# Will this change to a Trainium2 kernel pass its check?

The kernel runs 3 model parts in a row (gemma270, modernb, openelm) on the 8 cores of one Trainium2 chip. It is written with Tile and Bass and kept as a source tree under src/, which a build step joins into one file. The check builds it, runs it in the instruction-level simulator with the race detector on, and compares the outputs with a reference. The source before the change passes.

## The change

~~~diff
--- a/src/common/stream.py
+++ b/src/common/stream.py
@@ -1,3 +1,4 @@
+from src.common.order import after
 START = 6
 ROW = 640
 class Stream:
@@ -8,11 +9,12 @@
         self.count, self.ring = 0, START
         self.held, self.sent = [], []
         self.waiting, self.live = [], {}
-    def aside(self, queue, name, tile, pieces):
+    def aside(self, queue, name, tile, pieces, behind=()):
         sem = self.core.tc.alloc_semaphore(name)
-        with self.core.tc.tile_critical(name=name, done={(sem, 16 * len(pieces)): [tile]}):
+        with self.core.tc.tile_critical(name=name, done={(sem, 16 * len(pieces)): [tile]}) as section:
             for place, src in pieces:
                 queue.dma_start(out=tile[place] if isinstance(place, tuple) else place, in_=src).then_inc(sem, 16)
+        after(self.core, section, *behind)
     def under_way(self, n):
         self.ring = n
     def into(self, tile, pieces):
--- a/src/gemma270/front.py
+++ b/src/gemma270/front.py
@@ -1,9 +1,9 @@
 from src.common.arena import view
-from src.common.hw import ACT
+from src.common.hw import ACT, ALU
 from src.common.matmul import cols
 from src.common.pipe import Pipe
 from src.gemma270.attend import BANK_KEYS
-from src.gemma270.config import A, B, DIM, EPS, GROUPS, HEAD
+from src.gemma270.config import A, B, DIM, EPS, G_A, G_A2, G_KN, GAINS, HEAD
 from src.gemma270.project import norm_tiles
 from src.gemma270.qkv import KeysValues, Queries, go
 TILES = (0, 1, 2), (3, 4)
@@ -20,7 +20,7 @@
         work = lambda g: [core.tile(f"g.work_{x}{g.tag}") for x in "ab"]
         self.a = KeysValues(pipe, 0, A, at(3), at(4), at(5), at(3, 64), norm_tiles(core, A.size), work(A))
         self.b = KeysValues(pipe, 0, B, at(7), at(6), at(5, 256), at(7, 96), norm_tiles(core, B.size), work(B))
-        both = [core.tile(f"g.work_{x}Q") for x in "ab"]
+        both = [core.tile(f"g0.work_{x}Q") for x in "ab"]
         self.qa = Queries(core, 0, A, [(b[0], 0)], both)
         self.qb = Queries(core, 0, B, [(b[1], 1), (b[2], 2)], both)
         self.x_rows, self.turn_rows, self.ident = (core.tile(t) for t in ("g.x_rows", "g.turn_rows", "ident"))
@@ -45,6 +45,17 @@
             out, src = self.core.tile(name), view(self.banks[2], 4, ROWS)[:, 2 * j : 2 * j + 2, :].rearrange("p s i -> p i s")
             emit = lambda: self.nc.vector.tensor_copy(out[:].rearrange("p (i s) -> p i s", s=2), src)
             self.pipe.dve(emit, writes=[out], banks=[2])
+    def gain_columns(self):
+        out, rows, gains, v = self.banks[7][:, 256 : 256 + GAINS], self.core.tile("gain_rows"), self.core.tile("gains"), self.nc.vector
+        emit = lambda: self.nc.tensor.matmul(out, rows[:], self.ident[0:GAINS, 0:GAINS], start=True, stop=True)
+        self.pipe.pe(emit, reads=[rows, self.ident], banks=[7])
+        self.pipe.dve(lambda: v.tensor_copy(gains[:, 0:GAINS], out), writes=[gains], banks=[7])
+        def scale():
+            for first, count, scale, shift in ((G_A, 10, DIM**0.5, DIM**0.5), (G_KN, 4, HEAD**0.5, 0.0), (G_A2, 30, DIM**0.5, DIM**0.5)):
+                cut = gains[:, first : first + count]
+                done = v.tensor_scalar(cut, cut, scale, shift, ALU.mult, ALU.add)
+            return done
+        self.pipe.dve(scale, reads=[gains], writes=[gains], single=False)
     def fill(self, n):
         self.pipe.fill(self.banks[SPARE], SPARE, n)
     def run(self):
@@ -53,6 +64,7 @@
             for half in range(2):
                 self.turn_tokens(half)
                 self.columns(half, A)
+            self.gain_columns()
             self.fill(1)
             a.square(), a.scale()
             a.add_up()
@@ -64,7 +76,6 @@
             self.fill(2)
             a.norm()
             a.project_keys()
-            go(pipe, "g.go")
             self.angles()
             b.add_up()
             a.key_square(), a.turn()
@@ -72,6 +83,7 @@
             a.project_values()
             a.key_rstd(), a.combine()
             a.key(), a.value()
+            go(pipe, "g.go")
             b.scale(), b.rstd(), b.norm()
             self.fill(3)
             b.project_keys(), b.project_values()
--- a/src/gemma270/plan.py
+++ b/src/gemma270/plan.py
@@ -23,7 +23,7 @@
         Buf("g.last_old", [DIM_TILES, 64], F32, "g1.ffnB", "g1.postB"),
         Buf("g.last_log", [64], F32, "g1.ffnB", "g1.postB"),
         Buf("g.last_r", [64], F32, "g1.ffnB", "g1.postB"),
-        *(Buf(f"g.work_{x}Q", [512], F32, "g0.front", "g0.first") for x in "ab"),
+        *(Buf(f"g{i}.work_{x}Q", [512], F32, *stages) for i, stages in enumerate((("g0.front", "g0.first"), ("g1.behindB", "g1.behindB"))) for x in "ab"),
     ]
     for g in GROUPS:
         b += [Buf(f"g.work_{x}{g.tag}", [2, g.size], F32, "g0.front", "g0.front") for x in "ab"]
--- a/src/gemma270/stretches.py
+++ b/src/gemma270/stretches.py
@@ -49,7 +49,7 @@
     res = ffn.residual(pipe, (sums, 0, 1), tiles)
     kv = KeysValues(pipe, i, B, (sums, 128, 1), (one, 0, 4), (ffn.bank, 0, 2), (sums, 256, 1), tiles)
     out = Output(pipe, i, A, (y, 0, 3), (two, 0, 5), norm_tiles(core, A.size))
-    q = Queries(core, i, B, [(mix, 6), (one, 4)])
+    q = Queries(core, i, B, [(mix, 6), (one, 4)], [core.tile(f"g1.work_{x}Q") for x in "ab"])
     with pipe.section(ACT.Exp):
         res.square()
         att.rows()
@@ -90,13 +90,16 @@
         kv.key_rstd()
         att.place(1, True)
         kv.combine()
-        go(pipe, "g.go2")
         out.project()
         kv.key()
+        go(pipe, "g.go2")
         kv.value()
         q.project(pipe, 0)
-        finish(out, between=lambda: (q.square(pipe, 0), q.project(pipe, 1), q.square(pipe, 1), pipe.fill(sums, 1, 4)))
-    return pipe.anchors, q
+        turns = [step for part in range(2) for step in q.turn(pipe, part)]
+        finish(out, between=lambda: (turns[0](), q.square(pipe, 0), q.project(pipe, 1), q.square(pipe, 1), pipe.fill(sums, 1, 4)))
+        for step in turns[1:]:
+            step()
+    return pipe.anchors
 class WideAttention(Attention):
     def __init__(self, pipe, i, wide, two, mix):
         places = {4: (wide, 0, 0), 3: (two, 0, 4), 2: (wide, 0, 0)}
@@ -185,13 +188,6 @@
         kv.value()
         q.square(pipe, 0)
     return pipe.anchors, q
-def turn_queries(core, q):
-    pipe = Pipe(core, "g1.turnB")
-    q.adopt(pipe)
-    with pipe.section():
-        for part in range(len(q.places)):
-            for step in q.turn(pipe, part):
-                step()
 def behind_a(core, ffn):
     pipe = Pipe(core, "g1.behindA")
     wide, two = pipe.bank(0, [3 * BANK_KEYS]), pipe.bank(4, [2 * BANK_KEYS])
--- a/src/schedule.py
+++ b/src/schedule.py
@@ -15,7 +15,7 @@
 def buffers():
     shared = [
         Buf("tables", [168], F32, "load", "late"),
-        Buf("gain_rows", [128], BF16, "load", "load", parts=48),
+        Buf("gain_rows", [128], BF16, "load", "g0.front", parts=48),
         Buf("gain_rows2", [128], BF16, "load", "late", parts=40),
         Buf("gains", [88], F32, "load", "end"),
         Buf("ident", [128], BF16, "load", "end"),
@@ -47,9 +47,6 @@
         stream.aside(nc.gpsimd, name, *load)
     weights = g_plan.weights(core.ins, 0)
     stream.queue([x, weights[0], turn, *weights[1:3]])
-    consts.gain_columns(core, gains, 0, g_config.GAINS)
-    root = 640.0**0.5
-    scale_gains(core, [(g_config.G_A, 10, root, root), (g_config.G_KN, 4, 16.0, 0.0), (g_config.G_A2, 30, root, root)])
 def late_tables(core):
     consts.gain_columns(core, core.tile("gain_rows2"), g_config.GAINS, 88)
     scale_gains(core, [(m_config.G_A, 24, 768.0**0.5, 0.0), (o_config.G_M, 12, 1536.0**0.5, 0.0), (o_config.G_KN, 1, 8.0, 0.0)])
@@ -57,7 +54,7 @@
     m_load.key_positions(core)
     m_load.to_columns(core)
     m_load.mask(core)
-PAUSE = 11
+PAUSE = 13
 def gemma(core):
     ex = g_qkv.exchange(core, 0)
     end, queries = g_front.front(core)
@@ -65,7 +62,8 @@
         sent = g_qkv.send(core, 0, g, ex)
     ex.close()
     rows = core.tile("gain_rows2")
-    core.stream.aside(core.nc.gpsimd, "late_gains", rows, consts.gain_pieces(rows, g_config.GAINS, m_config.gain_rows(core.ins) + o_config.gain_rows(core.ins)))
+    pieces = consts.gain_pieces(rows, g_config.GAINS, m_config.gain_rows(core.ins) + o_config.gain_rows(core.ins))
+    core.stream.aside(core.nc.gpsimd, "late_gains", rows, pieces, [sent])
     core.stream.under_way(3)
     core.stream.hold(core.tile("g.go"))
     core.stream.queue([*g_plan.weights(core.ins, 0)[3:], *g_plan.weights(core.ins, 1)[:PAUSE]])
@@ -86,7 +84,7 @@
     core.stream.release(*g_plan.gated_weights(0))
     return ffn, ex
 def second_layer(core, before, ex):
-    _, q = stretches.behind_b(core, 1, before)
+    stretches.behind_b(core, 1, before)
     sent = g_qkv.send(core, 1, B, ex)
     ex.close()
     core.stream.hold(core.tile("g.go2"))
@@ -94,7 +92,6 @@
     core.stream.under_way(2)
     core.stream.queue([*m_plan.weights(core.ins), o_plan.cache(core)[0]])
     core.stream.release("g1.w_k", "g1.w_v", "g1.w_q")
-    stretches.turn_queries(core, q)
     a, b = Ffn(core, 1, A), Ffn(core, 1, B)
     stretches.behind_a(core, a)
     core.stream.release("g1.w_o")
~~~

## Review

The diff moves gain columns into front.py, delays g.go and g.go2, adds g1.work tiles and turns queries inside behind_b. In what order does src/schedule.py issue loads, front, sends, holds and releases around the changed lines?

~~~text
$ cat -n src/schedule.py | sed -n '1,80p'
1	from src.common import consts, core as core_module
2	from src.common.arena import Arena, Buf
3	from src.common.exchange import arrived
4	from src.common.hw import BF16, F32
5	from src.common.order import behind
6	from src.common.stream import Stream
7	from src.gemma270 import config as g_config, front as g_front, load as g_load, output as g_output, plan as g_plan, qkv as g_qkv, stretches
8	from src.gemma270.config import A, B
9	from src.gemma270.ffn import Ffn
10	from src.gemma270.last import Last
11	from src.modernb import attend as m_attend, config as m_config, ffn as m_ffn, load as m_load, plan as m_plan, qkv as m_qkv
12	from src.openelm import attend as o_attend, cache as o_cache, config as o_config, ffn as o_ffn, output as o_output, plan as o_plan, project as o_project, qkv as o_qkv
13	STAGES = ["load"] + g_plan.STAGES[:3] + ["late"] + g_plan.STAGES[3:]
14	STAGES += ["o.cache", "m.qkv", "m.att", "m.out", "m.ffn", "o.qkv", "o.att", "o.out", "o.ffn", "end"]
15	def buffers():
16	    shared = [
17	        Buf("tables", [168], F32, "load", "late"),
18	        Buf("gain_rows", [128], BF16, "load", "load", parts=48),
19	        Buf("gain_rows2", [128], BF16, "load", "late", parts=40),
20	        Buf("gains", [88], F32, "load", "end"),
21	        Buf("ident", [128], BF16, "load", "end"),
22	        Buf("ones", [128], BF16, "load", "end"),
23	        Buf("zeros", [512], BF16, "load", "end"),
24	        Buf("head_ones", [128], BF16, "load", "end"),
25	        Buf("turn", [128], BF16, "late", "end"),
26	        Buf("owner", [40], BF16, "late", "end"),
27	        Buf("mine", [8], F32, "load", "end"),
28	        Buf("where", [2], F32, "load", "late"),
29	        Buf("eps", [8], F32, "load", "end"),
30	    ]
31	    return shared + g_plan.buffers() + m_plan.buffers() + o_plan.buffers()
32	def scale_gains(core, parts):
33	    g = core.tile("gains")
34	    for first, count, scale, shift in parts:
35	        consts.affine(core, g[:, first : first + count], g[:, first : first + count], scale, shift)
36	def begin(core):
37	    core.act.want("Exp")
38	    consts.make(core)
39	    core.warm.start(8)
40	    g_load.key_positions(core)
41	    x, turn = g_load.loads(core)
42	    stream, nc = core.stream, core.nc
43	    gains = core.tile("gain_rows")
44	    stream.aside(nc.scalar, "gains", gains, consts.gain_pieces(gains, 0, g_config.gain_rows(core.ins)))
45	    consts.where(core)
46	    for name, load in (("angles", m_load.loads(core)), ("tables", consts.table_load(core)), ("mine", consts.mine_load(core))):
47	        stream.aside(nc.gpsimd, name, *load)
48	    weights = g_plan.weights(core.ins, 0)
49	    stream.queue([x, weights[0], turn, *weights[1:3]])
50	    consts.gain_columns(core, gains, 0, g_config.GAINS)
51	    root = 640.0**0.5
52	    scale_gains(core, [(g_config.G_A, 10, root, root), (g_config.G_KN, 4, 16.0, 0.0), (g_config.G_A2, 30, root, root)])
53	def late_tables(core):
54	    consts.gain_columns(core, core.tile("gain_rows2"), g_config.GAINS, 88)
55	    scale_gains(core, [(m_config.G_A, 24, 768.0**0.5, 0.0), (o_config.G_M, 12, 1536.0**0.5, 0.0), (o_config.G_KN, 1, 8.0, 0.0)])
56	    consts.unpack_tables(core)
57	    m_load.key_positions(core)
58	    m_load.to_columns(core)
59	    m_load.mask(core)
60	PAUSE = 11
61	def gemma(core):
62	    ex = g_qkv.exchange(core, 0)
63	    end, queries = g_front.front(core)
64	    for g in (A, B):
65	        sent = g_qkv.send(core, 0, g, ex)
66	    ex.close()
67	    rows = core.tile("gain_rows2")
68	    core.stream.aside(core.nc.gpsimd, "late_gains", rows, consts.gain_pieces(rows, g_config.GAINS, m_config.gain_rows(core.ins) + o_config.gain_rows(core.ins)))
69	    core.stream.under_way(3)
70	    core.stream.hold(core.tile("g.go"))
71	    core.stream.queue([*g_plan.weights(core.ins, 0)[3:], *g_plan.weights(core.ins, 1)[:PAUSE]])
72	    core.stream.release("g0.w_k", "g0.w_v", "g0.w_q")
73	    with behind(core, *end, sent):
74	        g_load.mask(core)
75	    return second_layer(core, *first_layer(core, queries))
76	def first_layer(core, queries):
77	    stretches.first(core, queries)
78	    end = stretches.attend_b(core)
79	    with behind(core, *end):
80	        late_tables(core)
~~~

src/schedule.py line 41 to 52 issue the gain load on nc.scalar and the streams before front; the aside for gain_rows2 stands at line 68, the hold on g.go at line 70. What do lines 81 to 156 issue after the second layer's send?

~~~text
$ cat -n src/schedule.py | sed -n '80,156p'
80	        late_tables(core)
81	    _, q = stretches.between(core, Ffn(core, 0, A).section())
82	    ex = g_qkv.exchange(core, 1)
83	    g_qkv.send(core, 1, A, ex)
84	    core.stream.release("g0.w_o")
85	    ffn = Ffn(core, 0, B).section(lambda pipe: q.guests(pipe, [0]))
86	    core.stream.release(*g_plan.gated_weights(0))
87	    return ffn, ex
88	def second_layer(core, before, ex):
89	    _, q = stretches.behind_b(core, 1, before)
90	    sent = g_qkv.send(core, 1, B, ex)
91	    ex.close()
92	    core.stream.hold(core.tile("g.go2"))
93	    core.stream.queue([*g_plan.weights(core.ins, 1)[PAUSE:]])
94	    core.stream.under_way(2)
95	    core.stream.queue([*m_plan.weights(core.ins), o_plan.cache(core)[0]])
96	    core.stream.release("g1.w_k", "g1.w_v", "g1.w_q")
97	    stretches.turn_queries(core, q)
98	    a, b = Ffn(core, 1, A), Ffn(core, 1, B)
99	    stretches.behind_a(core, a)
100	    core.stream.release("g1.w_o")
101	    last = Last(core)
102	    with behind(core, sent):
103	        for g in (A, B):
104	            last.gather(g)
105	        for name in ("m.q", "o.q"):
106	            core.nc.gpsimd.memset(core.tile(name)[:], 0.0)
107	    ex = m_qkv.exchange(core)
108	    b.section(last.guests(a))
109	    core.stream.release(*g_plan.gated_weights(1))
110	    last.section(b)
111	    return (a, b), ex
112	def modernb(core, ffns, ex):
113	    weights = o_plan.weights(core.ins)
114	    end = m_qkv.front(core)
115	    m_qkv.send(core, ex)
116	    ex.close()
117	    core.stream.release("m.w_k", "m.w_v", "m.w_q")
118	    keys_values = core.tile("m.keys"), core.tile("m.vals")
119	    core.stream.hold_sent(core.tile("m.k"), core.tile("m.v"))
120	    core.stream.queue([o_plan.cache(core)[1], *weights[:5]])
121	    with behind(core, *end):
122	        for ffn in ffns:
123	            ffn.add(warm=False)
124	        for g in (A, B):
125	            g_output.rows(core, g, (0, 3))
126	        for n in range(5):
127	            o_cache.key_columns(core, n)
128	    core.stream.release("o.k_past")
129	    with behind(core, arrived(core, *keys_values)):
130	        g_output.send(core)
131	    m_attend.attend(core)
132	    core.stream.release("m.w_o")
133	    m_ffn.ffn(core)
134	    core.stream.release("m.w_gate", "m.w_up", "m.w_down")
135	def openelm(core):
136	    with behind(core, o_qkv.take(core)):
137	        o_cache.value_rows(core)
138	    core.stream.release("o.v_past")
139	    core.stream.hold(core.tile("o.h"))
140	    core.stream.queue(o_plan.weights(core.ins)[5:])
141	    values = o_qkv.values(core, o_qkv.qkv(core))
142	    o_qkv.place(core)
143	    for copy in values:
144	        core.nc.scalar.copy(*copy)
145	    o_attend.attend(core)
146	    o_project.project_out(core)
147	    o_ffn.ffn(core)
148	    o_output.finish(core)
149	def run(tc, stack, ins, outs):
150	    arena = Arena(tc, stack, buffers(), STAGES)
151	    scratch = stack.enter_context(tc.sbuf_pool(name="scratch", bufs=2))
152	    core = core_module.Core(tc, ins, outs, arena, scratch)
153	    core.stream = Stream(core)
154	    begin(core)
155	    modernb(core, *gemma(core))
156	    openelm(core)
~~~

src/schedule.py line 70 holds the stream on g.go and line 71 cuts the second layer's weights at PAUSE. How does src/common/stream.py count, hold, wait and release transfers, and what does aside return or signal?

~~~text
$ cat -n src/common/stream.py | sed -n '1,62p'
1	START = 6
2	ROW = 640
3	class Stream:
4	    def __init__(self, core):
5	        self.core = core
6	        self.tiles = {}
7	        self.sems = [core.tc.alloc_semaphore(f"load{i}") for i in range(START)]
8	        self.count, self.ring = 0, START
9	        self.held, self.sent = [], []
10	        self.waiting, self.live = [], {}
11	    def aside(self, queue, name, tile, pieces):
12	        sem = self.core.tc.alloc_semaphore(name)
13	        with self.core.tc.tile_critical(name=name, done={(sem, 16 * len(pieces)): [tile]}):
14	            for place, src in pieces:
15	                queue.dma_start(out=tile[place] if isinstance(place, tuple) else place, in_=src).then_inc(sem, 16)
16	    def under_way(self, n):
17	        self.ring = n
18	    def into(self, tile, pieces):
19	        nc = self.core.nc
20	        pieces = [cut for place, src in pieces for cut in short_rows(tile[place], src)]
21	        sem = self.sems[self.count % self.ring]
22	        self.count += 1
23	        with self.core.tc.tile_critical(name=f"load{self.count}", done={(sem, 16 * len(pieces)): [tile, *self.held, *self.sent]}):
24	            if self.held:
25	                nc.sync.keepalive_nop([nc.sync.lower_ap(t[:]) for t in self.held])
26	            if self.sent:
27	                nc.sync.clobber_nop([nc.sync.lower_ap(t[:]) for t in self.sent])
28	            self.held, self.sent = [], []
29	            for dst, src in pieces:
30	                nc.sync.dma_start(out=dst, in_=src).then_inc(sem, 16)
31	    def load(self, name, source, shape, parts=128):
32	        t = self.core.arena.chunk(name, shape, parts=parts)
33	        self.live[name] = self.core.arena.last_chunk
34	        self.into(t, source if isinstance(source, list) else [((slice(0, parts),), source)])
35	        self.tiles[name] = t
36	    def queue(self, loads):
37	        self.waiting += loads
38	        self.pump()
39	    def release(self, *names):
40	        for name in names:
41	            del self.live[name]
42	        self.pump()
43	    def pump(self):
44	        while self.waiting and (len(self.waiting[0]) == 2 or self.free(self.waiting[0][2])):
45	            x = self.waiting.pop(0)
46	            self.into(*x) if len(x) == 2 else self.load(*x)
47	    def free(self, shape):
48	        lo, hi = self.core.arena.next_chunk(shape)
49	        return all(hi <= a or b <= lo for a, b in self.live.values())
50	    def hold(self, *tiles):
51	        self.held += tiles
52	    def hold_sent(self, *tiles):
53	        self.sent += tiles
54	    def __getitem__(self, name):
55	        return self.tiles[name]
56	def short_rows(dst, src):
57	    n = src.shape[-1]
58	    size = next(n // k for k in range(1, n + 1) if n % k == 0 and n // k <= ROW)
59	    at = lambda t, c: t[(*[slice(None)] * (len(t.shape) - 1), slice(c, c + size))]
60	    return [(at(dst, c), at(src, c)) for c in range(0, n, size)]
61	def rows_of(ap, tiles):
62	    return ap.rearrange("(k p) n -> p k n", k=tiles)
~~~

src/common/stream.py lines 21 to 30 give each load the semaphore count modulo ring and attach held tiles to the next load; aside has a semaphore of its own. Which banks and tiles does src/gemma270/front.py use around line 45 and in run?

~~~text
$ cat -n src/gemma270/front.py | sed -n '1,80p'
1	from src.common.arena import view
2	from src.common.hw import ACT
3	from src.common.matmul import cols
4	from src.common.pipe import Pipe
5	from src.gemma270.attend import BANK_KEYS
6	from src.gemma270.config import A, B, DIM, EPS, GROUPS, HEAD
7	from src.gemma270.project import norm_tiles
8	from src.gemma270.qkv import KeysValues, Queries, go
9	TILES = (0, 1, 2), (3, 4)
10	ROWS = 80
11	SPARE = 6
12	class Front:
13	    def __init__(self, core):
14	        self.core, self.nc = core, core.nc
15	        pipe = self.pipe = Pipe(core, "g0.front")
16	        for eps in (DIM * EPS, HEAD * EPS):
17	            core.eps(eps)
18	        self.banks = b = [pipe.bank(i, [BANK_KEYS]) for i in range(8)]
19	        at = lambda i, column=0: (b[i], column, i)
20	        work = lambda g: [core.tile(f"g.work_{x}{g.tag}") for x in "ab"]
21	        self.a = KeysValues(pipe, 0, A, at(3), at(4), at(5), at(3, 64), norm_tiles(core, A.size), work(A))
22	        self.b = KeysValues(pipe, 0, B, at(7), at(6), at(5, 256), at(7, 96), norm_tiles(core, B.size), work(B))
23	        both = [core.tile(f"g.work_{x}Q") for x in "ab"]
24	        self.qa = Queries(core, 0, A, [(b[0], 0)], both)
25	        self.qb = Queries(core, 0, B, [(b[1], 1), (b[2], 2)], both)
26	        self.x_rows, self.turn_rows, self.ident = (core.tile(t) for t in ("g.x_rows", "g.turn_rows", "ident"))
27	    def transposes(self, bank, tile, blocks):
28	        out = view(self.banks[bank], len(blocks), ROWS)
29	        def emit():
30	            for i, block in enumerate(blocks):
31	                done = self.nc.tensor.matmul(out[:, i, :], block, self.ident[0:ROWS, 0:ROWS], start=True, stop=True)
32	            return done
33	        self.pipe.pe(emit, reads=[tile, self.ident], banks=[bank])
34	    def turn_tokens(self, half):
35	        self.transposes(half, self.x_rows, [self.x_rows[:, s, cols(k)] for k in TILES[half] for s in range(2)])
36	    def columns(self, half, g):
37	        tiles, x = TILES[half], self.core.tile("g.x" + g.tag)
38	        src = view(self.banks[half], 2 * len(tiles), ROWS).rearrange("p (k s) i -> p k i s", s=2)[:, :, g.first // 2 : (g.first + g.size) // 2, :]
39	        dst = x[:, tiles[0] : tiles[-1] + 1, :].rearrange("p k (i s) -> p k i s", s=2)
40	        self.pipe.dve(lambda: self.nc.vector.tensor_copy(dst, src), writes=[(x, half)], banks=[half])
41	    def turn_angles(self):
42	        self.transposes(2, self.turn_rows, [self.turn_rows[:, j, s, :] for j in range(2) for s in range(2)])
43	    def angles(self):
44	        for j, name in enumerate(("g.cos", "g.sin")):
45	            out, src = self.core.tile(name), view(self.banks[2], 4, ROWS)[:, 2 * j : 2 * j + 2, :].rearrange("p s i -> p i s")
46	            emit = lambda: self.nc.vector.tensor_copy(out[:].rearrange("p (i s) -> p i s", s=2), src)
47	            self.pipe.dve(emit, writes=[out], banks=[2])
48	    def fill(self, n):
49	        self.pipe.fill(self.banks[SPARE], SPARE, n)
50	    def run(self):
51	        a, b, qa, pipe = self.a, self.b, self.qa, self.pipe
52	        with pipe.section(ACT.Exp):
53	            for half in range(2):
54	                self.turn_tokens(half)
55	                self.columns(half, A)
56	            self.fill(1)
57	            a.square(), a.scale()
58	            a.add_up()
59	            a.rstd()
60	            for half in range(2):
61	                self.columns(half, B)
62	            self.turn_angles()
63	            b.square()
64	            self.fill(2)
65	            a.norm()
66	            a.project_keys()
67	            go(pipe, "g.go")
68	            self.angles()
69	            b.add_up()
70	            a.key_square(), a.turn()
71	            a.key_add_up()
72	            a.project_values()
73	            a.key_rstd(), a.combine()
74	            a.key(), a.value()
75	            b.scale(), b.rstd(), b.norm()
76	            self.fill(3)
77	            b.project_keys(), b.project_values()
78	            b.key_square(), b.turn()
79	            b.key_add_up()
80	            b.key_rstd(), b.combine()
~~~

src/gemma270/front.py imports Pipe at line 4 and issues run within one of its sections. How does src/common/pipe.py order engines, banks and tile accesses within a section?

~~~text
$ cat -n src/common/pipe.py | sed -n '1,80p'
1	from contextlib import contextmanager
2	from src.common.hw import BANK_BYTES, BANK_F32, F32, width
3	from src.common.order import after
4	PE, DVE, ACTE = "pe", "dve", "act"
5	class Pipe:
6	    def __init__(self, core, name):
7	        self.core, self.name = core, name
8	        nc = core.nc
9	        self.engines = {PE: nc.tensor, DVE: nc.vector, ACTE: nc.scalar}
10	        if core.pipe_sems is None:
11	            core.pipe_sems = {e: core.tc.alloc_semaphore(f"pipe_{e}") for e in self.engines}
12	        self.sem = core.pipe_sems
13	        self.count = dict.fromkeys(self.engines, 0)
14	        self.seen = {e: dict.fromkeys(self.engines, 0) for e in self.engines}
15	        self.knew = {}
16	        self.parts = {}
17	        self.bank_users = {}
18	        self.bank_tiles = {}
19	        self.used = {}
20	        self.anchors = []
21	    def bank(self, first, shape, dtype=F32):
22	        tile = self.core.arena.bank(first, shape, dtype)
23	        size = width(dtype)
24	        for n in shape:
25	            size *= n
26	        return self.adopt(tile, range(first, first + -(-size // BANK_BYTES)))
27	    def adopt(self, tile, banks):
28	        for b in banks:
29	            self.bank_tiles.setdefault(b, []).append(tile)
30	        return tile
31	    @contextmanager
32	    def section(self, func=None, behind=()):
33	        core, done = self.core, {}
34	        with core.tc.tile_critical(name=self.name, done=done) as section:
35	            if func is not None:
36	                core.act.enter(section, func)
37	            yield
38	            for tile, steps in self.used.values():
39	                for e, n in steps.items():
40	                    done.setdefault((self.sem[e], n), []).append(tile)
41	            for e, n in self.count.items():
42	                if n:
43	                    done.setdefault((self.sem[e], n), [])
44	        after(core, section, *behind)
45	        nc = core.nc
46	        self.anchors = [nc.tensor.nop(), nc.vector.nop(), nc.scalar.nop()]
47	        for x in self.anchors:
48	            after(core, x, section)
49	    def cells(self, item):
50	        tile, part = item if isinstance(item, tuple) else (item, None)
51	        mine = self.parts.setdefault(id(tile), {})
52	        cell = mine.setdefault(part, [None, {}])
53	        return tile, cell, list(mine.values()) if part is None else [cell] + ([mine[None]] if None in mine else [])
54	    def needs(self, e, reads, writes, banks):
55	        out = {}
56	        def want(f, n):
57	            if n > self.seen[e][f]:
58	                out[f] = max(out.get(f, 0), n)
59	        for x in reads:
60	            for writer, _ in self.cells(x)[2]:
61	                if writer and (writer[0] != e or e != PE):
62	                    want(*writer)
63	        for x in writes:
64	            for writer, readers in self.cells(x)[2]:
65	                for f, n in [*([writer] if writer else []), *readers.items()]:
66	                    if f != e or e != PE:
67	                        want(f, n)
68	        for b in banks:
69	            for f, n in self.bank_users.get(b, {}).items():
70	                if f != e:
71	                    want(f, n)
72	        covered = lambda f, n: any(g != f and self.knew[g, m].get(f, 0) >= n for g, m in out.items())
73	        return {f: n for f, n in out.items() if not covered(f, n)}
74	    def step(self, e, emit, reads=(), writes=(), banks=(), single=True):
75	        engine = self.engines[e]
76	        needs = sorted(self.needs(e, reads, writes, banks).items())
77	        for f, n in needs:
78	            for g, m in {**self.knew[f, n], f: n}.items():
79	                self.seen[e][g] = max(self.seen[e][g], m)
80	        carried = needs.pop() if needs and single and e != PE else None
~~~

src/common/pipe.py lines 54 to 73 wait for other engines on the tiles that a step names, and for the step's own engine except on PE. The change touches stretches, front and the go calls. How does src/gemma270/qkv.py define go and turn, and which tiles do they read or write?

~~~text
$ cat -n src/gemma270/qkv.py | sed -n '1,80p'
1	from src.common import rope
2	from src.common.arena import view
3	from src.common.exchange import Exchange
4	from src.common.hw import ACT, ALU, F32, P
5	from src.common.matmul import chain, cols, project
6	from src.gemma270.config import DIM_TILES, EPS, G_A, G_KN, G_QN, GROUPS, HEAD
7	from src.gemma270.project import Norm
8	def gain_pair(core, first, i):
9	    return core.gain(first + 2 * i), core.gain(first + 2 * i + 1)
10	def exchange(core, i):
11	    return Exchange(core, [core.tile(f"g{i}.{t}{g.tag}") for g in GROUPS for t in ("keys", "vals")], 4)
12	def go(pipe, name):
13	    flag = pipe.core.tile(name)
14	    pipe.dve(lambda: pipe.core.nc.vector.memset(flag[:], 0.0), writes=[flag])
15	class KeysValues(Norm):
16	    def __init__(self, pipe, i, g, sums, key, value, key_sums, tiles, work=None):
17	        super().__init__(pipe, g, sums, tiles)
18	        core, s, n = self.core, f"g{i}.", g.size
19	        self.first_gain = G_A + 5 * i
20	        self.x, self.h, self.k, self.v = (core.tile(t + g.tag) for t in ("g.x", s + "h", s + "k", s + "v"))
21	        self.weights = core.stream[s + "w_k"], core.stream[s + "w_v"]
22	        self.key_view, self.key_bank = view(key[0], 2, n, start=key[1]), key[2]
23	        self.value_view, self.value_bank = value[0][0:n, value[1] : value[1] + HEAD], value[2]
24	        self.key_sum_view, self.key_sum_bank = key_sums[0][:, key_sums[1] : key_sums[1] + n], key_sums[2]
25	        self.tables = core.tile("g.cos"), core.tile("g.sin")
26	        self.key_gains = gain_pair(core, G_KN, i)
27	        self.a, self.b = work or [core.tmp("work_b", [P, 2, n], F32) for _ in range(2)]
28	    def square(self):
29	        self.squares(self.x[:], reads=[self.x])
30	    def scale(self):
31	        self.times(self.z[:], self.z, self.x[:], self.first_gain, reads=[self.x])
32	    def rstd(self):
33	        self.factors()
34	    def norm(self):
35	        self.scaled(self.h)
36	    def project_keys(self):
37	        def emit():
38	            for e in range(2):
39	                done = project(self.core, self.key_view[:, e, :], self.weights[0], cols(e), self.h, DIM_TILES)
40	            return done
41	        self.pipe.pe(emit, reads=[self.h, self.weights[0]], banks=[self.key_bank])
42	    def project_values(self):
43	        emit = lambda: chain(self.core, self.value_view, [(self.h[:, d, :], self.weights[1][:, d, :]) for d in range(DIM_TILES)])
44	        self.pipe.pe(emit, reads=[self.h, self.weights[1]], banks=[self.value_bank])
45	    def project(self):
46	        self.project_keys(), self.project_values()
47	    def key_square(self):
48	        sq = self.sq[:, 0:2, :]
49	        self.pipe.act(lambda: self.nc.scalar.activation(sq, self.key_view, ACT.Square), writes=[self.sq], banks=[self.key_bank])
50	    def key_add_up(self):
51	        def emit():
52	            for e in range(2):
53	                done = self.nc.tensor.matmul(self.key_sum_view, self.ones[:], self.sq[:, e, :], start=e == 0, stop=e == 1)
54	            return done
55	        self.pipe.pe(emit, reads=[self.sq, self.ones], banks=[self.key_sum_bank])
56	    def key_rstd(self):
57	        act, eps = self.nc.scalar, self.core.eps(HEAD * EPS)
58	        self.pipe.act(lambda: act.activation(self.log[:], self.key_sum_view, ACT.Ln, bias=eps), reads=[self.core.tile("eps")], writes=[self.log], banks=[self.key_sum_bank])
59	        self.pipe.act(lambda: act.activation(self.r[:], self.log[:], ACT.Exp, scale=-0.5), reads=[self.log], writes=[self.r])
60	    def turn(self):
61	        x, (cos, sin) = self.key_view, (t[:, self.g.cols] for t in self.tables)
62	        half = lambda t: lambda e: t[:, e, :]
63	        emit = lambda: rope.turned_pair(self.nc.vector, half(self.a), half(self.b), half(x), *self.key_gains, cos, sin)
64	        self.pipe.dve(emit, reads=[*self.tables, self.gains], writes=[self.a, self.b], banks=[self.key_bank], single=False)
65	    def combine(self):
66	        def emit():
67	            for e, op in enumerate((ALU.subtract, ALU.add)):
68	                done = self.nc.vector.tensor_tensor(self.a[:, e, :], self.a[:, e, :], self.b[:, e, :], op)
69	            return done
70	        self.pipe.dve(emit, reads=[self.a, self.b], writes=[self.a], single=False)
71	    def key(self):
72	        emit = lambda: self.nc.vector.tensor_tensor(self.k[:], self.a[:], self.r[:].unsqueeze(1).to_broadcast([P, 2, self.g.size]), ALU.mult)
73	        self.pipe.dve(emit, reads=[self.a, self.r], writes=[self.k])
74	    def value(self):
75	        self.pipe.act(lambda: self.nc.scalar.copy(self.v[:], self.value_view), writes=[self.v], banks=[self.value_bank])
76	def send(core, i, g, ex):
77	    s = f"g{i}."
78	    k, v, all_keys, all_vals = (core.tile(s + t + g.tag) for t in ("k", "v", "keys", "vals"))
79	    ex.gather(all_keys[:].rearrange("p r e n -> p r (e n)"), k[:].rearrange("p e n -> p (e n)"), "R p f -> S p R f", all_keys)
80	    return ex.gather(all_vals[:], v[:], "R (j i) e -> S (R i) j e", all_vals, i=16)
~~~

src/gemma270/qkv.py lines 12 to 14 make go a DVE memset of the flag with no reads, so the DVE position alone places it. How does class Queries in lines 81 to 133 turn, square, project and adopt banks, and does it read the gains tile?

~~~text
$ cat -n src/gemma270/qkv.py | sed -n '81,133p'
81	class Queries:
82	    def __init__(self, core, i, g, places, work=None):
83	        s = f"g{i}."
84	        self.core, self.g, self.places, self.heads, self.work = core, g, places, 4 // len(places), work
85	        self.h, self.q, self.sq = (core.tile(s + t + g.tag) for t in ("h", "q", "qsq"))
86	        self.weight, self.tables, self.gains = core.stream[s + "w_q"], (core.tile("g.cos"), core.tile("g.sin")), gain_pair(core, G_QN, i)
87	    def view(self, j):
88	        return self.places[j][0][:, 0 : self.heads * 2 * self.g.size].rearrange("p (h e n) -> p h e n", h=self.heads, e=2)
89	    def rows(self, t, j, e):
90	        return t[:, e, :, j * self.heads : (j + 1) * self.heads, :].rearrange("p b h q -> p h b q")
91	    def adopt(self, pipe):
92	        for tile, bank in self.places:
93	            pipe.adopt(tile, [bank])
94	    def project(self, pipe, j, heads=None):
95	        def emit():
96	            for a in heads or range(self.heads):
97	                for e in range(2):
98	                    done = project(self.core, self.view(j)[:, a, e, :], self.weight, cols(2 * (j * self.heads + a) + e), self.h, DIM_TILES)
99	            return done
100	        pipe.pe(emit, reads=[self.h, self.weight], banks=[self.places[j][1]])
101	    def square(self, pipe, j):
102	        def emit():
103	            for e in range(2):
104	                done = self.core.nc.scalar.activation(self.rows(self.sq, j, e), self.view(j)[:, :, e, :].rearrange("p h (b q) -> p h b q", q=32), ACT.Square)
105	            return done
106	        pipe.act(emit, writes=[(self.sq, j)], banks=[self.places[j][1]], single=False)
107	    def turn(self, pipe, j):
108	        v, x, bank, n, heads = self.core.nc.vector, self.view(j), self.places[j][1], self.g.size, self.heads
109	        tables, gains, reads = (t[:, self.g.cols] for t in self.tables), self.gains, [*self.tables, self.core.tile("gains")]
110	        cos, sin = (t.unsqueeze(1).to_broadcast([P, heads, n]) for t in tables)
111	        if self.work:
112	            tiles = self.work
113	            a, b = (t[:, 0 : heads * 2 * n].rearrange("p (h e n) -> p h e n", h=heads, e=2) for t in tiles)
114	        else:
115	            tiles = a, b = [self.core.tmp(t, [P, heads, 2, n], F32) for t in ("work_a", "work_b")]
116	        def products(out, tile, swap, table):
117	            def emit():
118	                for e in range(2):
119	                    f = 1 - e if swap else e
120	                    done = v.scalar_tensor_tensor(out[:, :, e, :], x[:, :, f, :], gains[f], table, ALU.mult, ALU.mult)
121	                return done
122	            pipe.dve(emit, reads=reads, writes=[tile], banks=[bank], single=False)
123	        def combine():
124	            def emit():
125	                for e, op in enumerate((ALU.subtract, ALU.add)):
126	                    split = lambda t: t[:, :, e, :].rearrange("p h (b q) -> p h b q", q=32)
127	                    done = v.tensor_tensor(self.rows(self.q, j, e), split(a), split(b), op)
128	                return done
129	            pipe.dve(emit, reads=tiles, writes=[(self.q, j)], single=False)
130	        return [lambda: products(a, tiles[0], False, cos), lambda: products(b, tiles[1], True, sin), combine]
131	    def guests(self, pipe, parts):
132	        self.adopt(pipe)
133	        return [step for j in parts for step in self.turn(pipe, j)]
~~~

The second layer's section in src/gemma270/stretches.py now turns queries inside behind_b. Which banks do att, mix, one, two and sums hold there?

~~~text
$ cat -n src/gemma270/stretches.py | sed -n '1,80p'
1	from src.common.hw import ACT
2	from src.common.pipe import Pipe
3	from src.gemma270.attend import BANK_KEYS, Attention
4	from src.gemma270.config import A, B, DIM_TILES
5	from src.gemma270.project import Output, norm_tiles
6	from src.gemma270.qkv import KeysValues, Queries, go
7	def finish(out, before=lambda: None, between=lambda: None):
8	    out.square()
9	    before()
10	    out.add_up()
11	    out.scale()
12	    out.rstd()
13	    between()
14	    out.norm(), out.add()
15	    out.second_square(), out.second()
16	    out.add_up()
17	    out.second_rstd()
18	def first(core, queries):
19	    pipe = Pipe(core, "g0.first")
20	    y, one, two, mix = (pipe.bank(b, [BANK_KEYS]) for b in (3, 4, 5, 6))
21	    att = Attention(pipe, 0, A, {1: (one, 0, 4), 0: (two, 0, 5)}, (0, 7), [(mix, 0, 6), (y, 0, 3)], (y, 508, 3))
22	    out = Output(pipe, 0, A, (y, 0, 3), (two, 0, 5), norm_tiles(core, A.size))
23	    queries.adopt(pipe)
24	    with pipe.section(ACT.Exp):
25	        att.rows()
26	        for b in (1, 0):
27	            att.begin(b)
28	        for part in range(2):
29	            queries.square(pipe, part)
30	        pipe.fill(mix, 6, 6)
31	        for b in (1, 0):
32	            att.exponentials(b)
33	            att.normalize(b)
34	            att.turn(b)
35	            pipe.fill(mix, 6, 3)
36	            att.copy(b, 0), att.copy(b, 1)
37	        for step in [step for part in range(2) for step in queries.turn(pipe, part)]:
38	            step()
39	        for b in (1, 0):
40	            att.finish(b, False)
41	        out.project()
42	        finish(out, lambda: pipe.fill(one, 4, 2), lambda: pipe.fill(one, 4, 9))
43	    return pipe.anchors
44	def behind_b(core, i, ffn):
45	    pipe = Pipe(core, f"g{i}.behindB")
46	    sums, y, one, two, mix = (pipe.bank(b, [BANK_KEYS]) for b in (1, 3, 4, 5, 6))
47	    att = Attention(pipe, i, A, {1: (one, 0, 4), 0: (two, 0, 5)}, (0, 7), [(mix, 0, 6), (y, 0, 3)], (y, 508, 3))
48	    tiles = norm_tiles(core, B.size)
49	    res = ffn.residual(pipe, (sums, 0, 1), tiles)
50	    kv = KeysValues(pipe, i, B, (sums, 128, 1), (one, 0, 4), (ffn.bank, 0, 2), (sums, 256, 1), tiles)
51	    out = Output(pipe, i, A, (y, 0, 3), (two, 0, 5), norm_tiles(core, A.size))
52	    q = Queries(core, i, B, [(mix, 6), (one, 4)])
53	    with pipe.section(ACT.Exp):
54	        res.square()
55	        att.rows()
56	        att.scores(1)
57	        res.add_up()
58	        att.scores(0)
59	        pipe.fill(y, 3, 2)
60	        att.top(1)
61	        res.take()
62	        att.shift(1)
63	        res.scale()
64	        res.rstd()
65	        res.norm()
66	        att.exponentials(1)
67	        att.normalize(1)
68	        att.turn(1)
69	        res.add()
70	        pipe.fill(y, 3, 2)
71	        kv.square()
72	        att.copy(1, 0)
73	        att.top(0), att.shift(0)
74	        att.copy(1, 1)
75	        kv.scale()
76	        att.exponentials(0)
77	        kv.add_up()
78	        kv.rstd()
79	        att.mix(1)
80	        att.normalize(0)
~~~

The diff imports after from src/common/order.py into stream.py and calls it with the section and sent. What do after and behind do with a section, and does the file accept a section as the first argument?

~~~text
$ cat -n src/common/order.py | sed -n '1,18p'
1	from contextlib import ExitStack, contextmanager
2	from concourse import mybir
3	def ins_of(x):
4	    inner = getattr(x, "ins", x)
5	    return x if isinstance(inner, (tuple, list)) else inner
6	def after(core, later, *earlier):
7	    info = mybir.DependencyInfo(mybir.DependencyClass.NoSync, mybir.DependencyReason.DATA)
8	    for e in earlier:
9	        core.tc.add_manual_dep(ins_of(later), ins_of(e).name, info, reason="order set by hand")
10	def as_written(core, *engines):
11	    names = {"PE": mybir.EngineType.PE, "DVE": mybir.EngineType.DVE, "ACT": mybir.EngineType.Activation, "Pool": mybir.EngineType.Pool, "SP": mybir.EngineType.SP}
12	    return core.tc.manual_schedule(engines={names[e] for e in engines})
13	@contextmanager
14	def behind(core, *earlier):
15	    with ExitStack() as stack:
16	        for e in earlier:
17	            stack.enter_context(core.tc.issue_after(ins_of(e)))
18	        yield
~~~

src/common/order.py line 6 adds a NoSync edge from a section to an earlier instruction. What does src/common/exchange.py return from gather as sent?

~~~text
$ cat -n src/common/exchange.py | sed -n '1,18p'
1	from contextlib import ExitStack
2	from src.common.hw import ALL_CORES
3	def arrived(core, *tiles):
4	    pool = core.nc.gpsimd
5	    return pool.keepalive_nop([pool.lower_ap(t[:]) for t in tiles])
6	class Exchange:
7	    def __init__(self, core, outs, sems):
8	        self.stack = ExitStack()
9	        self.cc = self.stack.enter_context(core.tc.collective(replica_groups=ALL_CORES, shared_outs=[o[:] for o in outs], sems=sems))
10	        self.slot = 0
11	    def gather(self, dst, src, pattern, whole, **sizes):
12	        sem = self.cc.sems[self.slot]
13	        self.slot += 1
14	        inc = self.cc.remote_dma_broadcast_einops(dst, src, remote_sem=sem, repeat=pattern, sizes=sizes or None)
15	        self.cc.wait_inc(sem, inc, acquire=[whole[:]])
16	        return self.cc.last_trigger
17	    def close(self):
18	        self.stack.close()
~~~

src/common/exchange.py line 16 returns the last trigger. What does src/gemma270/project.py read of the gains tile in the norm, output and residual steps, and do the pipe steps name gains among their reads?

~~~text
$ cat -n src/gemma270/project.py | sed -n '1,80p'
1	from src.common import norms
2	from src.common.arena import view
3	from src.common.hw import ACT, ALU, BF16, F32, P
4	from src.common.matmul import chain, cols
5	from src.gemma270.config import DIM, DIM_TILES, EPS, G_A2, G_M, G_M2
6	def output_bank(core, g):
7	    n = g.size
8	    bank = core.arena.bank(g.out_bank, [DIM_TILES * n])
9	    own = g.sum_bank == g.out_bank
10	    return bank, view(bank, DIM_TILES, n), bank[:, DIM_TILES * n : (DIM_TILES + 1) * n] if own else None
11	def norm_tiles(core, n):
12	    shape = [P, DIM_TILES, n]
13	    return core.tmp("sq", shape, BF16), core.tmp("work_a", shape, F32), core.tmp("rstd_ln", [P, n], F32), core.tmp("rstd", [P, n], F32)
14	class Norm:
15	    def __init__(self, pipe, g, sums, tiles):
16	        core = pipe.core
17	        self.pipe, self.core, self.nc, self.g = pipe, core, core.nc, g
18	        self.sq, self.z, self.log, self.r = tiles
19	        self.shape = [P, DIM_TILES, g.size]
20	        self.sum_view, self.sum_bank = sums[0][:, sums[1] : sums[1] + g.size], sums[2]
21	        self.gains, self.ones = core.tile("gains"), core.tile("ones")
22	    def squares(self, x, reads=(), banks=()):
23	        self.pipe.act(lambda: self.nc.scalar.activation(self.sq[:], x, ACT.Square), reads=reads, writes=[self.sq], banks=banks)
24	    def add_up(self):
25	        def emit():
26	            for k in range(DIM_TILES):
27	                done = self.nc.tensor.matmul(self.sum_view, self.ones[:], self.sq[:, k, :], start=k == 0, stop=k == DIM_TILES - 1)
28	            return done
29	        self.pipe.pe(emit, reads=[self.sq, self.ones], banks=[self.sum_bank])
30	    def times(self, out, tile, x, first_gain, reads=(), banks=()):
31	        emit = lambda: self.nc.vector.tensor_tensor(out, x, self.core.gain_block(first_gain, DIM_TILES, self.g.size), ALU.mult)
32	        self.pipe.dve(emit, reads=[self.gains, *reads], writes=[tile], banks=banks)
33	    def factors(self, out=None):
34	        act, out, eps = self.nc.scalar, self.r if out is None else out, self.core.eps(DIM * EPS)
35	        self.pipe.act(lambda: act.activation(self.log[:], self.sum_view, ACT.Ln, bias=eps), reads=[self.core.tile("eps")], writes=[self.log], banks=[self.sum_bank])
36	        self.pipe.act(lambda: act.activation(out[:], self.log[:], ACT.Exp, scale=-0.5), reads=[self.log], writes=[out])
37	    def scaled(self, out):
38	        emit = lambda: self.nc.vector.tensor_tensor(out[:], self.z[:], self.r[:].unsqueeze(1).to_broadcast(self.shape), ALU.mult)
39	        self.pipe.dve(emit, reads=[self.z, self.r], writes=[out])
40	class Residual(Norm):
41	    def __init__(self, pipe, g, y, sums, first_gain, plus, tiles):
42	        super().__init__(pipe, g, sums, tiles)
43	        (self.y, self.bank), self.first_gain, self.plus = y, first_gain, plus
44	        self.x = self.core.tile("g.x" + g.tag)
45	    def square(self):
46	        self.squares(self.y, banks=[self.bank])
47	    def scale(self):
48	        self.times(self.z[:], self.z, self.y, self.first_gain, banks=[self.bank])
49	    def take(self):
50	        emit = lambda: self.nc.vector.tensor_tensor(self.log[:], self.sum_view, self.plus[:], ALU.add)
51	        self.pipe.dve(emit, reads=[self.plus], writes=[self.log], banks=[self.sum_bank])
52	    def rstd(self):
53	        if self.plus is None:
54	            return self.factors()
55	        act = self.nc.scalar
56	        self.pipe.act(lambda: act.activation(self.log[:], self.log[:], ACT.Ln), reads=[self.log], writes=[self.log])
57	        self.pipe.act(lambda: act.activation(self.r[:], self.log[:], ACT.Exp, scale=-0.5), reads=[self.log], writes=[self.r])
58	    def norm(self):
59	        self.scaled(self.z)
60	    def add(self):
61	        self.pipe.dve(lambda: self.nc.vector.tensor_tensor(self.x[:], self.x[:], self.z[:], ALU.add), reads=[self.x, self.z], writes=[self.x])
62	class Output(Residual):
63	    def __init__(self, pipe, i, g, y, sums, tiles):
64	        view_of = view(y[0], DIM_TILES, g.size, start=y[1])
65	        super().__init__(pipe, g, (view_of, y[2]), sums, G_A2 + 5 * i, None, tiles)
66	        s = f"g{i}."
67	        self.second_gain, self.weight = G_M + 5 * i, self.core.stream[s + "w_o"]
68	        self.mix, self.h, self.r2, self.eps2 = (self.core.tile(s + t + g.tag) for t in ("mix", "h2", "r2", "eps2"))
69	    def project(self, tiles=range(DIM_TILES)):
70	        def emit():
71	            for o in tiles:
72	                done = chain(self.core, self.y[:, o, :], [(self.weight[:, 2 * a + e, cols(o)], self.mix[:, e, a, :]) for a in range(4) for e in range(2)])
73	            return done
74	        self.pipe.pe(emit, reads=[self.mix, self.weight], banks=[self.bank])
75	    def add_normed(self):
76	        self.square(), self.add_up(), self.scale(), self.rstd(), self.norm(), self.add()
77	    def second(self):
78	        self.times(self.h[:], self.h, self.x[:], self.second_gain, reads=[self.x])
79	    def second_square(self):
80	        self.squares(self.x[:], reads=[self.x])
~~~

src/gemma270/project.py lines 30 to 32 name gains among the reads. How does src/gemma270/config.py set the gain indices and the group sizes?

~~~text
$ cat -n src/gemma270/config.py | sed -n '1,29p'
1	LAYERS = 2
2	DIM_TILES = 5
3	DIM = 640
4	HEADS = 4
5	HEAD = 256
6	HIDDEN_TILES = 16
7	EPS = 1e-6
8	TOKENS = 160
9	class Group:
10	    def __init__(self, tag, first, size, hidden_step, **banks):
11	        self.tag, self.first, self.size = tag, first, size
12	        self.cols = slice(first, first + size)
13	        self.blocks = size // 32
14	        self.first_block = first // 32
15	        self.key_tiles = size // 16
16	        self.hidden_step = hidden_step
17	        self.out_bank, self.sum_bank, self.query_banks = banks["out"], banks["sums"], banks["queries"]
18	A = Group("A", 0, 64, 4, out=3, sums=3, queries=(6,))
19	B = Group("B", 64, 96, 2, out=2, sums=1, queries=(6, 2))
20	GROUPS = (A, B)
21	HIDDEN_BANKS = (0, 1, 7)
22	KEY_BANK, VALUE_BANK = 4, 5
23	G_A, G_QN, G_KN, G_A2, G_M, G_M2 = 0, 10, 14, 18, 28, 38
24	def gain_row(ins, name, first, count):
25	    return ins[f"gemma270_{name}"].rearrange("l (k p) -> (l k) p", p=128), first, count, 1
26	def gain_rows(ins):
27	    names = ("g_a", G_A, 10), ("g_qn", G_QN, 4), ("g_kn", G_KN, 4), ("g_a2", G_A2, 10), ("g_m", G_M, 10), ("g_m2", G_M2, 10)
28	    return [gain_row(ins, *x) for x in names]
29	GAINS = 48
~~~

config.py line 23 keeps the three scaled slices apart; group B of 96 needs 2 heads times 2 times 96, or 384, of the 512 work columns. Does each reader keep its wait, and does any edge of late_gains or PAUSE 13 block?

## Verdict

1. The change moves the gain columns into the front pipe, delays g.go and g.go2, turns the second layer's B queries inside behind_b, sets PAUSE to 13 and orders late_gains behind sent.
2. Gains: ordinary code ordered them before (schedule.py 50-52). Now pipe.py 54-73 makes the steps in the front section wait, and project.py 32 and qkv.py 64 and 109 name gains as read. Slices 0-10, 14-18 and 18-48 are disjoint (config.py 23).
3. Bank 7: b uses columns 0-96 and 96-192 (front.py 22), the gains 256-304; bank 7 steps wait across engines. gain_rows now lives until g0.front.
4. Work tiles: 2*2*96 = 384 of 512 columns fit. Pipe orders both parts; banks 6 and 4 stay in the section that owns them (stretches.py 46, 52).
5. PAUSE: into's order and semaphores stay, since lines 69-94 of schedule.py queue the same list; only the hold moves two loads later.
6. Holds: front and behind_b take layer weights queued ahead of the held load, so no cycle was found.
7. late_gains has its own semaphore, and its NoSync edge only follows a trigger traced earlier (order.py 6-9, exchange.py 16).
8. The weightiest risk, the ring size after the new buffers, was not laid out in full and stays open. The likely outcome is a pass.

Forecast: passes.

## The check

~~~text
tile_stack_gemma270_modernb_openelm.py: 47 modules, 2430 lines
Relative error of output 0 in the simulator: 5.278e-03
Relative error of output 1 in the simulator: 6.068e-03
Relative error of output 2 in the simulator: 6.617e-03
1 passed
~~~

## What the pass rests on

The check printed that the changed kernel passes, with errors of 5.278e-03 to 6.617e-03, so the ring size left open did no harm. The gain copy now rests on the wait that banks=[7] makes between PE and DVE. Which lines of front.py and pipe.py carry that bank?

~~~text
$ grep -rnE 'banks=\[7\]|bank_users|gain_columns|at\(7|tensor_copy' src
src/modernb/attend.py:50:        step, op = (self.pipe.dve, self.nc.vector.tensor_copy) if a % 3 == 1 else (self.pipe.act, self.nc.scalar.copy)
src/modernb/attend.py:59:        for rows, step, op, bank in zip(HALVES, (self.pipe.act, self.pipe.dve), (self.nc.scalar.copy, self.nc.vector.tensor_copy), self.mix_halves(a)):
src/modernb/load.py:15:        nc.vector.tensor_copy(core.tile(name)[:], ps[:, j, :])
src/schedule.py:51:    consts.gain_columns(core, core.tile("gain_rows2"), g_config.GAINS, 88)
src/common/pipe.py:17:        self.bank_users = {}
src/common/pipe.py:69:            for f, n in self.bank_users.get(b, {}).items():
src/common/pipe.py:99:            self.bank_users[b] = {e: n}
src/common/consts.py:49:    core.nc.vector.tensor_copy(core.tile("turn")[:], raw[:, 0:P])
src/common/consts.py:50:    core.nc.vector.tensor_copy(core.tile("owner")[:], raw[:, P : P + 40])
src/common/consts.py:61:def gain_columns(core, rows, first, last):
src/common/consts.py:65:    core.nc.vector.tensor_copy(core.tile("gains")[:, first:last], ps[:, 0:n])
src/gemma270/output.py:8:    nc.vector.tensor_copy(y[:], core.tile("g.x" + g.tag)[:])
src/gemma270/output.py:10:    for s, copy in enumerate((nc.vector.tensor_copy, nc.scalar.copy)):
src/gemma270/last.py:18:        self.nc.gpsimd.tensor_copy(self.cut(self.old[:], g), odd(self.core.tile("g.x" + g.tag)[:]))
src/gemma270/front.py:22:        self.b = KeysValues(pipe, 0, B, at(7), at(6), at(5, 256), at(7, 96), norm_tiles(core, B.size), work(B))
src/gemma270/front.py:40:        self.pipe.dve(lambda: self.nc.vector.tensor_copy(dst, src), writes=[(x, half)], banks=[half])
src/gemma270/front.py:46:            emit = lambda: self.nc.vector.tensor_copy(out[:].rearrange("p (i s) -> p i s", s=2), src)
src/gemma270/front.py:48:    def gain_columns(self):
src/gemma270/front.py:51:        self.pipe.pe(emit, reads=[rows, self.ident], banks=[7])
src/gemma270/front.py:52:        self.pipe.dve(lambda: v.tensor_copy(gains[:, 0:GAINS], out), writes=[gains], banks=[7])
src/gemma270/front.py:67:            self.gain_columns()
src/gemma270/attend.py:101:        step, op = (self.pipe.dve, nc.vector.tensor_copy) if h else (self.pipe.act, nc.scalar.copy)
src/gemma270/attend.py:121:        step, op = (self.pipe.dve, nc.vector.tensor_copy) if on_dve else (self.pipe.act, nc.scalar.copy)
src/openelm/output.py:10:    nc.vector.tensor_copy(y[:].rearrange("p k b -> p (k b)"), total[:, 0:288])
src/openelm/output.py:11:    for j, copy in enumerate((nc.vector.tensor_copy, nc.scalar.copy, nc.vector.tensor_copy)):
src/openelm/ffn.py:13:        nc.vector.tensor_copy(h[:, k].rearrange("p k (r c) -> p k r c", c=SEQS), whole[:].rearrange("p r (k c) -> p k r c", c=SEQS)[:, k])
src/openelm/cache.py:14:    copy = nc.scalar.copy if n % 2 else nc.vector.tensor_copy
src/openelm/cache.py:20:            core.nc.vector.tensor_copy(vals[:, n, :, 64 * half : 64 * half + 64], past[:, c, k, :].rearrange("p (j e) -> p j e", j=SLOTS))
src/openelm/attend.py:32:    nc.vector.tensor_copy(pt[:], ts[0:KEY_PARTS])
src/openelm/attend.py:52:        nc.vector.tensor_copy(x[half].rearrange("p g c -> p c g"), ps[half, 0:3, first : first + 4])
src/openelm/qkv.py:12:    nc.vector.tensor_copy(x[:], y)
src/openelm/qkv.py:39:    nc.vector.tensor_copy(raw[:, 0:21], flat[:, 0:21])
src/openelm/qkv.py:40:    nc.vector.tensor_copy(raw[0:64, 21:24], flat[0:64, 21:24])
src/openelm/qkv.py:63:    dve, act = nc.vector.tensor_copy, nc.scalar.copy
~~~

The grep showed line 52 of front.py as the DVE copy of bank 7 and line 51 as the PE matmul that fills it, with pipe.py 69 deriving the wait. What does the check report once line 52 no longer names bank 7?

The change moves the gain columns from ordinary code into the body of the front section. The copy on front.py line 52 reads the 48 columns of bank 7 that the PE matmul on line 51 writes. The wait on the PE semaphore comes from banks=[7] there, through pipe.py lines 68 to 71. Without it the DVE copy has waited for the two token transposes through bank 1, not for this matmul, so the read of PSUM is unordered with the write and the race detector should report it.

~~~diff
--- a/src/gemma270/front.py
+++ b/src/gemma270/front.py
@@ -49,7 +49,7 @@
         out, rows, gains, v = self.banks[7][:, 256 : 256 + GAINS], self.core.tile("gain_rows"), self.core.tile("gains"), self.nc.vector
         emit = lambda: self.nc.tensor.matmul(out, rows[:], self.ident[0:GAINS, 0:GAINS], start=True, stop=True)
         self.pipe.pe(emit, reads=[rows, self.ident], banks=[7])
-        self.pipe.dve(lambda: v.tensor_copy(gains[:, 0:GAINS], out), writes=[gains], banks=[7])
+        self.pipe.dve(lambda: v.tensor_copy(gains[:, 0:GAINS], out), writes=[gains])
         def scale():
             for first, count, scale, shift in ((G_A, 10, DIM**0.5, DIM**0.5), (G_KN, 4, HEAD**0.5, 0.0), (G_A2, 30, DIM**0.5, DIM**0.5)):
                 cut = gains[:, first : first + count]
~~~

Data race: the race detector likely names a RaceCondition in PSUM bank 7 between the PE matmul of front.py line 51 and the DVE tensor_copy of line 52, within the g0.front section.

~~~text
tile_stack_gemma270_modernb_openelm.py: 47 modules, 2430 lines
E   concourse.bass_interp.WorkerRaceCondition: Worker process crashed during simulation: 1 (exit code 1), 2 (exit code 1), 3 (exit code 1), 4 (exit code 1), 5 (exit code 1), 6 (exit code 1), 7 (exit code 1), 8 (exit code 1)
E   Worker 1 raised bass_rust.PsumBankConflict: PSUM bank conflict (core 0): DVE READ(b7_9_202) and the earlier PE WRITE(b7_9_202) both use PSUM bank 7, partitions 0-31, and nothing orders them: the earlier instruction is PE instruction #27 and engine DVE is only synchronized with PE instructions through #26. Two engines may not access one 2048-byte PSUM bank within the same 32-partition quadrant at the same time, reads included and whether or not their bytes overlap (here partitions 0-127 on PE and 0-127 on DVE): the bank is one single-ported RAM per partition and the hardware does not arbitrate. On trn2 the NEFF runs to completion and NRT reports TRAINIUM_NC_ERROR_TYPE_PSUM_COLLISION (NRT_EXEC_COMPLETED_WITH_ERR, code 1004), a colliding read can return corrupted data and a colliding Activation or DVE write is mostly dropped; measured for every pairing of a PE write, an Activation read or write and a DVE read or write in one block, clean across quadrants and across banks. Order the two with a semaphore wait, or put them on different banks. (neuron-cc's scheduler fences such pairs, i
E   Prior Instruction I-246 :  PE Matmult wait:S[PE_88]>=8 out=[dt.float32@b7_9_202_set+256:[[512, 128], [1, 48]]] in=[dt.bfloat16@a_ident_108_set:[[128, 48], [1, 48]], dt.bfloat16@a_gain_rows_132_set:[[128, 48], [1, 128]]] start_tensor_calc=True stop_tensor_calc=True tile_size=(64, 128) tile_position=(0, 0)  update:S[pipe_pe]++1 layer=timed_kernel
E   Current Instruction I-247 : DVE TensorCopy wait:S[PE_88]>=8 out=[dt.float32@a_gains_209_set:[[88, 128], [1, 48]]] in=[dt.float32@b7_9_202_set+256:[[512, 128], [1, 48]]]  update:S[pipe_dve]++1 layer=timed_kernel
E   Prior WRITE AP: PhysicalAccessPattern(ap=[[512, 128], [1, 48]], offset=256, dtype=dt.float32, dynamic_ap_info=None, memref='b7_9_202', memsetref='b7_9_202_set', shape_register=None, bass_ap=None)
E   Current READ AP: PhysicalAccessPattern(ap=[[512, 128], [1, 48]], offset=256, dtype=dt.float32, dynamic_ap_info=None, memref='b7_9_202', memsetref='b7_9_202_set', shape_register=None, bass_ap=None)
E   Prior Instruction Traceback:
E     File "test_sim_stack_gemma270_modernb_openelm.py", line 1161, in test_tile_stack_gemma270_modernb_openelm
E       _rtest()
E     File "test_sim_stack_gemma270_modernb_openelm.py", line 867, in test_tile_stack_gemma270_modernb_openelm
E       _ret = tile_stack_gemma270_modernb_openelm_kernel(tc, ins, outs)
E     File "src/main.py:12, in tile_stack_gemma270_modernb_openelm_kernel
E       schedule__run(tc, stack, ins, outs)
E     File "src/schedule.py:152, in schedule__run
E       schedule__modernb(core, *schedule__gemma(core))
E     File "src/schedule.py:60, in schedule__gemma
E       end, queries = gemma270_front__front(core)
E     File "src/gemma270/front.py:102, in gemma270_front__front
E       return gemma270_front__Front(core).run()
E     File "src/gemma270/front.py:67, in run
E       self.gain_columns()
E     File "src/gemma270/front.py:51, in gain_columns
E       self.pipe.pe(emit, reads=[rows, self.ident], banks=[7])
E     File "src/common/pipe.py:104, in pe
E       return self.step(common_pipe__PE, emit, reads, (), banks)
E     File "src/common/pipe.py:83, in step
E       ins = emit()
E     File "src/gemma270/front.py:50, in <lambda>
E       emit = lambda: self.nc.tensor.matmul(out, rows[:], self.ident[0:gemma270_config__GAINS, 0:gemma270_config__GAINS], start=True, stop=True)
E   Current Instruction Traceback:
E     File "test_sim_stack_gemma270_modernb_openelm.py", line 1161, in test_tile_stack_gemma270_modernb_openelm
E       _rtest()
E     File "test_sim_stack_gemma270_modernb_openelm.py", line 867, in test_tile_stack_gemma270_modernb_openelm
E       _ret = tile_stack_gemma270_modernb_openelm_kernel(tc, ins, outs)
E     File "src/main.py:12, in tile_stack_gemma270_modernb_openelm_kernel
E       schedule__run(tc, stack, ins, outs)
E     File "src/schedule.py:152, in schedule__run
E       schedule__modernb(core, *schedule__gemma(core))
E     File "src/schedule.py:60, in schedule__gemma
E       end, queries = gemma270_front__front(core)
...
E       ins = emit()
E     File "src/gemma270/front.py:52, in <lambda>
E       self.pipe.dve(lambda: v.tensor_copy(gains[:, 0:gemma270_config__GAINS], out), writes=[gains])
E   (The other workers' errors are in this exception's `raised`, and on stderr.)
1 failed
~~~

## Why

In src/gemma270/front.py the PE step of line 51 writes 48 columns of PSUM bank 7, and the DVE copy of line 52 reads them into gains. Naming bank 7 on both steps makes src/common/pipe.py, lines 68 to 71, derive a wait of DVE on pipe_pe. The changed kernel passed. With banks=[7] removed from line 52 alone, it failed with WorkerRaceCondition, and worker 1 raised PsumBankConflict: DVE was synchronized with PE through instruction #26, while the matmul was #27. The runs do not isolate PAUSE 13, the late_gains edge, the moved go calls, the earlier query turns, the g1 work tiles or the longer gain_rows lifetime. In these runs, the gain copy held where its read of the bank was ordered behind the PE write that fills it, and failed where nothing ordered the two.

Read before the verdict: src/schedule.py:1-80, src/schedule.py:80-156, src/common/stream.py:1-62, src/gemma270/front.py:1-80, src/common/pipe.py:1-80, src/gemma270/qkv.py:1-80, src/gemma270/qkv.py:81-133, src/gemma270/stretches.py:1-80, src/common/order.py:1-18, src/common/exchange.py:1-18, src/gemma270/project.py:1-80, src/gemma270/config.py:1-29.
